# Will this change to a Trainium2 kernel pass its check?

The kernel runs 3 model parts in a row (w2v, aftf, olmo1) on the 8 cores of one Trainium2 chip. It is written with Tile and Bass and kept as a source tree under src/, which a build step joins into one file. The check builds it, runs it in the instruction-level simulator with the race detector on, and compares the outputs with a reference. The source before the change passes.

## The change

~~~diff
--- a/src/common/arena.py
+++ b/src/common/arena.py
@@ -17,7 +17,7 @@
         check(plan)
         base = nc.lookup_mloc(slab).addr
         self.t = {n: nc.alloc_sbuf_tensor_at(n, list(s), t, offset=base + o) for n, (o, s, t, _, _) in plan.items()}
-        for name, shape in (("y0_root", [1280, 1024]), ("y1_root", [512, 1024]), *((f"y2_root{c}", [256, 512]) for c in range(4))):
+        for name, shape in (("y0_root", [1280, 1024]), ("y1_root", [512, 1024]), ("y2_root", [256, 2048])):
             self.t[name] = nc.dram_tensor(name, shape, BF16)
         self.pair = [nc.alloc_psum_tensor(f"pair{i}", [128, 2, 512], F32) for i in range(PAIRS)]
     def __getitem__(self, name):
--- a/src/common/exchange.py
+++ b/src/common/exchange.py
@@ -27,7 +27,7 @@
     cc, sems = K.round
     arrived = next(sems)
     for place, src in parts(0):
-        K.nc.gpsimd.dma_start(out=place, in_=src)
+        K.nc.sync.dma_start(out=place, in_=src)
     for arm in K.tc.SwitchCoreId([mybir.EngineType.Pool], n=128):
         rank = arm.logical % CORES
         if rank:
--- a/src/common/stores.py
+++ b/src/common/stores.py
@@ -6,7 +6,7 @@
     exchange.to_root(K, dst, parts)
 def send_rows(K, dst, src):
     exchange.to_root(K, dst, lambda rank: [(dst[32 * rank : 32 * rank + 32, :], src[:, :])])
-def store(K, out, src, column=0):
+def store(K, out, src):
     with K.tc.If(K.rank == 0):
-        K.nc.sync.dma_start(out=K.outs[out][:, column : column + src.shape[1]], in_=src[:, :])
+        K.nc.sync.dma_start(out=K.outs[out][:, :], in_=src[:, :])
 
--- a/src/olmo1/down.py
+++ b/src/olmo1/down.py
@@ -26,7 +26,7 @@
         s.last(s.act, a["y1T"], a.pair[3])
 def total(K, ch):
     nc, a = K.nc, K.A
-    parts, res, yT, y, ident = a[f"p3_d{ch}"], a["y1T"], a[f"y3T{ch}"], a[f"y3_{ch}"], a["ident"]
+    parts, res, yT, y, ident = a[f"p3_d{ch}"], a["y1T"], a[f"y3T{ch}"], a["y3"], a["ident"]
     with section(K, f"total_olmo1_{ch}") as s:
         ps, rows = a.bank(4)[:, 0:128], a.half(6)[0:32, 0:512]
         nc.tensor.matmul(ps, lhsT=ident[:, :], rhs=res[:, 128 * (ch % 2) : 128 * (ch % 2) + 128], start=True, stop=False)
@@ -37,7 +37,7 @@
         for n in range(4):
             step = nc.tensor.transpose(rows[:, 128 * n : 128 * n + 128], yT[:, 32 * n : 32 * n + 32], ident[:, :])
         s.dve.wait(s.pe.tick(step))
-        s.dve.tick(nc.vector.tensor_copy(y[:, :], rows))
+        s.dve.tick(nc.vector.tensor_copy(y[:, 512 * ch : 512 * ch + 512], rows))
         s.last(s.pe, parts, res, ident, yT)
         s.last(s.dve, y, a.pair[2], a.pair[3])
 
--- a/src/olmo1/plan.py
+++ b/src/olmo1/plan.py
@@ -1,13 +1,13 @@
 from src.common.types import BF16, F32
 KB = 1024
-AT = {"gate00": 0, "gate01": 8, "up00": 46, "up01": 54, "gate10": 86, "gate11": 8, "up10": 16, "up11": 54}
-SPAN = {"gate00": (2, 15), "up00": (2, 15), "gate01": (2, 8), "up01": (2, 8), "gate10": (10, 16), "up10": (11, 16), "gate11": (9, 15), "up11": (9, 15)}
+AT = {"gate00": 0, "gate01": 8, "up00": 46, "up01": 54, "gate10": 16, "gate11": 54, "up10": 8, "up11": 54}
+SPAN = {"gate00": (2, 15), "up00": (2, 15), "gate01": (2, 8), "up01": (2, 8), "gate10": (11, 16), "up10": (9, 16), "gate11": (13, 15), "up11": (9, 12)}
 DOWN = {"dn00": (70, 13), "dn01": (78, 13), "dn10": (165, 16), "dn11": (26, 16)}
 PLAN = {
     **{n: (o * KB, (128, 8, 512), BF16, *SPAN[n]) for n, o in AT.items()},
     **{n: (o * KB, (128, 2, 2048), BF16, since, 17) for n, (o, since) in DOWN.items()},
-    **{f"ft0{i}": ((16 + i) * KB, (128, 512), BF16, 6, 9) for i in range(3)},
-    **{f"ft1{i}": ((62 + i) * KB, (128, 512), BF16, 12, 15) for i in range(3)},
+    **{f"ft0{i}": ((16 + i) * KB, (128, 512), BF16, 6, 8) for i in range(3)},
+    **{f"ft1{i}": ((62 + i) * KB, (128, 512), BF16, 11, 15) for i in range(3)},
     "z3_s": (67 * KB, (128, 8, 32), BF16, 15, 16),
     "z3_d": (135 * KB, (128, 8, 256), BF16, 11, 16),
     **{f"hid3_s{q}": ((62 + q) * KB, (128, 2, 256), BF16, 16, 17) for q in range(4)},
@@ -18,7 +18,7 @@
     **{f"p3_d{ch}": ((127 + 2 * ch) * KB, (128, 8, 128), BF16, 16, 17) for ch in range(4)},
     **{f"y3T{ch}": (67 * KB + 512 + 256 * (ch % 2), (128, 128), BF16, 17, 17) for ch in range(2)},
     **{f"y3T{ch}": (66 * KB + 512 + 256 * (ch % 2), (128, 128), BF16, 17, 17) for ch in (2, 3)},
-    **{f"y3_{ch}": ((121 + ch) * KB, (32, 512), BF16, 17, 17) for ch in range(4)},
+    "y3": (121 * KB, (32, 2048), BF16, 17, 17),
     "vec3": (197 * KB + 320, (128, 16), F32, 0, 15),
     "vec3_b": (197 * KB + 384, (128, 16), BF16, 0, 5),
 }
--- a/src/schedule.py
+++ b/src/schedule.py
@@ -39,7 +39,8 @@
         near.weigh(K)
         qkv.run(K, 0)
         load.residual(K)
-        qkv.run(K, 1, load.second(K) + aftf_load.early(K))
+        qkv.run(K, 1, load.second(K) + olmo1_load.gate_up(K, "up00", "up01", "gate00"))
+        load_(K, "olmo1_0", olmo1_load.gate_up(K, "gate01"))
         aftf_load.vectors(K)
         olmo1_load.vectors(K)
         aftf_load.biases(K)
@@ -53,16 +54,20 @@
         project.columns(K, A)
         gather(K, "hA_d", "hA_s")
         attend.steps(K, both, 4)
-        mlp.run(K, A, range(4), loads=olmo1_load.gate_up(K, "up00", "up01", "gate00", "gate01"))
-        mlp.run(K, A, downs=range(4))
+        fold = olmo1_fold.Fold(K, 0)
+        olmo1_fold.steps(K, fold, 10)
+        mlp.run(K, A, range(4), loads=aftf_load.early(K))
+        mlp.run(K, A, downs=range(4), beside=fold, every=2)
         scatter(K, "pA_d0", "pA_s0")
-        mlp.run(K, A, downs=range(4, 8))
+        mlp.run(K, A, downs=range(4, 8), beside=fold, every=2)
         pA = scatter(K, "pA_d1", "pA_s1", later=True)
         attend.steps(K, both, 5)
+        olmo1_fold.steps(K, fold)
         pA()
         scatter(K, "mixB_d", "mixB_s")
         aftf_load.cast(K)
     with exchange.round_of(K, 6, "x1_d", "hB_d", "mix2_d", "h2_d0", "h2_d1", "y0_root"):
+        load_(K, "olmo1_1", olmo1_load.gate_up(K, "up10", "up11"))
         finish.run(K, A, ("stg2", 0))
         enter.run(K, a["yA"])
         project.matmuls(K, B)
@@ -73,13 +78,14 @@
         x1()
         gather(K, "hB_d", "hB_s")
         near.flip(K)
-        fold = olmo1_fold.Fold(K, 0)
+        fold = olmo1_fold.Fold(K, 1)
         olmo1_fold.steps(K, fold, 4)
         warm.run(K, 40)
         mix.run(K, aftf_load.late(K))
         scatter(K, "mix2_d", "mix2_s")
-        olmo1_fold.steps(K, fold, 8)
+        olmo1_fold.steps(K, fold, 4)
         mlp.run(K, B, (0, 1))
+        load_(K, "olmo1_2", olmo1_load.gate_up(K, "gate10", "gate11"))
         project.matmuls(K, P)
         project.norm(K, P)
         mlp.run(K, B, (2,))
@@ -87,13 +93,10 @@
             project.columns(K, p)
             gather(K, p.hd, p.h)
         stores.send_stripes(K, a["y0_root"], w2v.A.stripes, a["yA"])
-        olmo1_fold.steps(K, fold)
-        load_(K, "olmo1_1", olmo1_load.gate_up(K, "up10", "up11", "gate11"))
+        olmo1_fold.steps(K, fold, 4)
         mlp.run(K, B, (3,), (0, 1))
-    fold = olmo1_fold.Fold(K, 1)
     with exchange.round_of(K, 5, "p2_0_d0", "p2_0_d1", "z3_d", "pB_d0", "pB_d1"):
-        olmo1_fold.steps(K, fold, 4)
-        mlp.run(K, C, range(4), range(4), loads=olmo1_load.gate_up(K, "gate10") + olmo1_load.down(K, "dn00", "dn01"))
+        mlp.run(K, C, range(4), range(4), loads=olmo1_load.down(K, "dn00", "dn01"))
         scatter(K, "p2_0_d0", "p2_0_s0")
         mlp.run(K, C, downs=range(4, 8))
         scatter(K, "p2_0_d1", "p2_0_s1")
@@ -106,15 +109,13 @@
         mlp.run(K, B, downs=(7,))
         mlp.run(K, D, range(4))
         down.residual(K)
-        olmo1_fold.steps(K, fold, 6)
-        mlp.run(K, D, downs=range(8), beside=fold, every=2)
         olmo1_fold.steps(K, fold)
+        mlp.run(K, D, downs=range(8))
         z3()
         scatter(K, "pB_d0", "pB_s0")
         scatter(K, "pB_d1", "pB_s1")
-    load_(K, "olmo1_2", olmo1_load.down(K, "dn10", "dn11"))
-    names = [f"p3_d{c}" for c in range(4)] + [f"y2_root{c}" for c in range(4)]
-    with exchange.round_of(K, 12, "p2_1_d0", "p2_1_d1", "y0_root", "y1_root", *names):
+    load_(K, "olmo1_3", olmo1_load.down(K, "dn10", "dn11"))
+    with exchange.round_of(K, 9, "p2_1_d0", "p2_1_d1", "y0_root", "y1_root", "y2_root", *(f"p3_d{c}" for c in range(4))):
         scatter(K, "p2_1_d0", "p2_1_s0")
         scatter(K, "p2_1_d1", "p2_1_s1")
         for q in range(4):
@@ -131,11 +132,10 @@
         stores.send_stripes(K, a["y1_root"], ((0, 1), (256, 1)), a["y2"])
         for c in range(4):
             down.total(K, c)
-            stores.send_rows(K, a[f"y2_root{c}"], a[f"y3_{c}"])
+        stores.send_rows(K, a["y2_root"], a["y3"])
     stores.store(K, 0, a["y0_root"])
     stores.store(K, 1, a["y1_root"])
-    for c in range(4):
-        stores.store(K, 2, a[f"y2_root{c}"], 512 * c)
+    stores.store(K, 2, a["y2_root"])
 def gather(K, dst, src, later=False):
     return exchange.gather(K, K.A[dst][:, :, :], K.A[src][:, :, :], later)
 def scatter(K, dst, src, later=False):
~~~

## Review

The diff moves the own-part copy in src/common/exchange.py from nc.gpsimd to nc.sync and cuts round 12 to 9. This look starts from that hunk: which semaphore, tick or wait orders the copies and remote sends against their producer and against the readers of the destination, and how does the round count its semaphores?

~~~text
$ cat -n src/common/exchange.py | sed -n '1,80p'
1	from contextlib import contextmanager
2	from concourse import mybir
3	from concourse.replica_groups import get_cc_xor_peer_info
4	from src.common.section import whole
5	from src.common.types import CORES, GROUPS
6	@contextmanager
7	def round_of(K, transfers, *filled):
8	    outs = [whole(K.A[n]) for n in filled]
9	    with K.tc.collective(replica_groups=GROUPS, shared_outs=outs, sems=transfers) as cc:
10	        K.round = (cc, iter(cc.sems))
11	        yield
12	        assert next(K.round[1], None) is None, "the round has transfers left"
13	def send(K, dst, src, later, **how):
14	    cc, sems = K.round
15	    arrived = next(sems)
16	    with K.nc.named_scope("send_" + src.tensor.name):
17	        inc = cc.remote_dma_broadcast_einops(dst, src, remote_sem=arrived, **how)
18	        if later:
19	            return lambda: cc.wait_inc(arrived, inc, acquire=[dst], block_collective=True)
20	        cc.wait_inc(arrived, inc, acquire=[dst])
21	def gather(K, dst, src, later=False):
22	    flat = src if len(src.shape) == 2 else src.rearrange("p k t -> p (k t)")
23	    return send(K, dst, flat, later, repeat="R p c -> S p R c")
24	def scatter(K, dst, src, later=False):
25	    return send(K, dst, src, later, rearrange="R p S c -> S p R c")
26	def to_root(K, dst, parts):
27	    cc, sems = K.round
28	    arrived = next(sems)
29	    for place, src in parts(0):
30	        K.nc.gpsimd.dma_start(out=place, in_=src)
31	    for arm in K.tc.SwitchCoreId([mybir.EngineType.Pool], n=128):
32	        rank = arm.logical % CORES
33	        if rank:
34	            peer = get_cc_xor_peer_info(arm.logical, rank)
35	            for place, src in parts(rank):
36	                cc.remote_dma(place, src, remote_sem=arrived, pid=peer.peer_pid, routing_id=peer.peer_routing_id, dma_engine_mask=peer.peer_dma_mask)
37	        else:
38	            masks = [get_cc_xor_peer_info(arm.logical + r, r).peer_dma_mask for r in range(1, CORES)]
39	            cc.wait_entry_barrier(synchronizes=[whole(dst)])
40	            cc.wait_inc(arrived, len(parts(0)) * sum(m.bit_count() for m in masks), acquire=[whole(dst)])
~~~

Lines 29-40 show that the own part is a plain DMA and the remote parts count on arrived; line 12 asserts that every round semaphore is used. The lines did not show what orders the DMA against its producer. This look opens the schedule from the diff: in which order do the moved folds, loads and sends stand?

~~~text
$ cat -n src/schedule.py | sed -n '1,80p'
1	from src.aftf import enter, mix, near
2	from src.aftf import groups as aftf_groups
3	from src.aftf import load as aftf_load
4	from src.aftf import plan as aftf_plan
5	from src.common import arena, consts, exchange, finish, mlp, project, stores, warm
6	from src.common.context import Kernel
7	from src.olmo1 import down, gateup
8	from src.olmo1 import enter as olmo1_enter
9	from src.olmo1 import fold as olmo1_fold
10	from src.olmo1 import load as olmo1_load
11	from src.olmo1 import plan as olmo1_plan
12	from src.w2v import attend, load, qkv
13	from src.w2v import enter as w2v_enter
14	from src.w2v import config as w2v
15	from src.w2v import plan as w2v_plan
16	from src.w2v.groups import GROUP
17	PLAN = {**consts.PLAN, **w2v_plan.PLAN, **aftf_plan.PLAN, **olmo1_plan.PLAN}
18	def run(tc, ins, outs):
19	    nc = tc.nc
20	    with nc.sbuf_tensor("arena", [128, arena.SIZE // 4], arena.F32) as slab:
21	        K = Kernel(tc, ins, outs, arena.Arena(nc, slab, PLAN))
22	        with tc.manual_schedule():
23	            stages(K)
24	def stages(K):
25	    a, load_ = K.A, K.stream.issue
26	    A, B, (C, D), P = GROUP["A"], GROUP["B"], aftf_groups.STRIPES, aftf_groups.PROJECT
27	    load_(K, "first", load.first(K))
28	    K.read_rank()
29	    load.norm_vectors(K)
30	    consts.make(K)
31	    load_(K, "heads", load.entered(K) + load.heads(K) + aftf_load.positions(K) + load.kept(K))
32	    load.other_vectors(K)
33	    with exchange.round_of(K, 6, "h0_1", "mixA_d", "mixB_d", "hA_d", "pA_d0", "pA_d1"):
34	        load.cast(K, 0, 16)
35	        w2v_enter.run(K)
36	        gather(K, "h0_1", "h0_s")
37	        load.biases(K)
38	        load.cast(K, 16, 39)
39	        near.weigh(K)
40	        qkv.run(K, 0)
41	        load.residual(K)
42	        qkv.run(K, 1, load.second(K) + aftf_load.early(K))
43	        aftf_load.vectors(K)
44	        olmo1_load.vectors(K)
45	        aftf_load.biases(K)
46	        both = attend.Attend(K, (w2v.A, w2v.B))
47	        attend.steps(K, both, 12)
48	        scatter(K, "mixA_d", "mixA_s")
49	        olmo1_load.cast(K)
50	        attend.steps(K, both, 4)
51	        project.matmuls(K, A)
52	        project.norm(K, A)
53	        project.columns(K, A)
54	        gather(K, "hA_d", "hA_s")
55	        attend.steps(K, both, 4)
56	        mlp.run(K, A, range(4), loads=olmo1_load.gate_up(K, "up00", "up01", "gate00", "gate01"))
57	        mlp.run(K, A, downs=range(4))
58	        scatter(K, "pA_d0", "pA_s0")
59	        mlp.run(K, A, downs=range(4, 8))
60	        pA = scatter(K, "pA_d1", "pA_s1", later=True)
61	        attend.steps(K, both, 5)
62	        pA()
63	        scatter(K, "mixB_d", "mixB_s")
64	        aftf_load.cast(K)
65	    with exchange.round_of(K, 6, "x1_d", "hB_d", "mix2_d", "h2_d0", "h2_d1", "y0_root"):
66	        finish.run(K, A, ("stg2", 0))
67	        enter.run(K, a["yA"])
68	        project.matmuls(K, B)
69	        project.columns(K, aftf_groups.ENTER)
70	        x1 = gather(K, "x1_d", "x1_s", later=True)
71	        project.norm(K, B)
72	        project.columns(K, B)
73	        x1()
74	        gather(K, "hB_d", "hB_s")
75	        near.flip(K)
76	        fold = olmo1_fold.Fold(K, 0)
77	        olmo1_fold.steps(K, fold, 4)
78	        warm.run(K, 40)
79	        mix.run(K, aftf_load.late(K))
80	        scatter(K, "mix2_d", "mix2_s")
~~~

Lines 42-64 place the loads handed to qkv.run(K, 1) and the A phase; line 80 is the last line shown, so the later rounds' counts remain partly unread. The diff replaces aftf_load.early by gate_up there and moves both Folds earlier. This look opens src/olmo1/fold.py for both: how many steps has a Fold, which tiles and banks does each read or write, and what waits?

~~~text
$ cat -n src/olmo1/fold.py | sed -n '1,70p'
1	from src.common.section import section
2	from src.common.types import ALU
3	class Fold:
4	    def __init__(self, K, c):
5	        self.K, self.c, self.i, self.scaled, self.added = K, c, 0, [], []
6	        self.todo = [(w, k) for w in ("up", "gate") for k in range(8)]
7	    def into(self, s, _):
8	        self.s = s
9	    def step(self):
10	        if self.i < len(self.todo):
11	            self.scaled.append(self.scale(*self.todo[self.i]))
12	        if 0 < self.i <= len(self.todo):
13	            self.add(*self.todo[self.i - 1])
14	        self.i += 1
15	    def scale(self, w, k):
16	        s, a, nc = self.s, self.K.A, self.K.nc
17	        high, g, t = a[f"{w}{self.c}1"], a["vec3"], a[f"ft{self.c}{self.i % 3}"]
18	        s.last(s.dve, high, g, t)
19	        s.dve.wait(*self.added[-2:-1])
20	        return s.dve.tick(nc.vector.tensor_scalar(out=t[:, :], in0=high[:, k, :], scalar1=g[:, 8 + k : 9 + k], scalar2=None, op0=ALU.mult))
21	    def add(self, w, k):
22	        s, a, nc = self.s, self.K.A, self.K.nc
23	        low, g, t = a[f"{w}{self.c}0"], a["vec3"], a[f"ft{self.c}{(self.i - 1) % 3}"]
24	        s.dve.wait(self.scaled[self.i - 1])
25	        s.last(s.dve, low, g, t)
26	        self.added.append(s.dve.tick(nc.vector.scalar_tensor_tensor(out=low[:, k, :], in0=low[:, k, :], scalar=g[:, k : k + 1], in1=t[:, :], op0=ALU.mult, op1=ALU.add)))
27	def steps(K, fold, n=None):
28	    left = len(fold.todo) + 1 - fold.i
29	    n = left if n is None else min(n, left)
30	    if not n:
31	        return
32	    with section(K, f"fold{fold.c}{fold.i}") as s:
33	        fold.into(s, None)
34	        for _ in range(n):
35	            fold.step()
~~~

The moved gate_up and early lists in the diff need the arena's own check. This look opens src/common/arena.py from its hunk: what does check(plan) refuse, how do offsets and since/until phases decide whether two tiles may share bytes, and does it see the real order of instructions or just the plan's numbers?

~~~text
$ cat -n src/common/arena.py | sed -n '1,60p'
1	from src.common.types import BF16, F32
2	SIZE = 207 * 1024
3	PAIRS = 4
4	def width(shape, dtype):
5	    n = 4 if dtype == F32 else 2
6	    for d in shape[1:]:
7	        n *= d
8	    return n
9	def check(plan):
10	    rows = [(o, o + width(s, t), a, b, n) for n, (o, s, t, a, b) in plan.items()]
11	    for i, (lo, hi, a, b, n) in enumerate(rows):
12	        assert hi <= SIZE and lo % 32 == 0, f"{n} ends at {hi}"
13	        for lo2, hi2, a2, b2, n2 in rows[:i]:
14	            assert hi <= lo2 or hi2 <= lo or b < a2 or b2 < a, f"{n} and {n2} share bytes in stages {max(a, a2)}..{min(b, b2)}"
15	class Arena:
16	    def __init__(self, nc, slab, plan):
17	        check(plan)
18	        base = nc.lookup_mloc(slab).addr
19	        self.t = {n: nc.alloc_sbuf_tensor_at(n, list(s), t, offset=base + o) for n, (o, s, t, _, _) in plan.items()}
20	        for name, shape in (("y0_root", [1280, 1024]), ("y1_root", [512, 1024]), *((f"y2_root{c}", [256, 512]) for c in range(4))):
21	            self.t[name] = nc.dram_tensor(name, shape, BF16)
22	        self.pair = [nc.alloc_psum_tensor(f"pair{i}", [128, 2, 512], F32) for i in range(PAIRS)]
23	    def __getitem__(self, name):
24	        return self.t[name]
25	    def bank(self, i):
26	        return self.pair[i // 2][:, i % 2, :]
27	    def half(self, i):
28	        return self.pair[i // 2][:, i % 2, :].bitcast(BF16)
~~~

fold.py 6-16 gives 17 steps, up k 0-7 before gate k 0-7; arena.py 13-14 shows that check compares offsets and plan stages, never instruction order. Hazard: early tiles, ft1 at 62-64 KB, gate10 at 16, up10 at 8, gate11 over up11 at 54. Following aftf_load.early from the diff, which tiles in src/aftf/plan.py share those bytes, and until when?

~~~text
$ cat -n src/aftf/plan.py | sed -n '1,60p'
1	from src.common.types import BF16, F32
2	KB = 1024
3	PLAN = {
4	    "pos": (42 * KB, (128, 4, 512), BF16, 0, 9),
5	    "nearT": (156 * KB + 256, (128, 1280), BF16, 0, 10),
6	    "wq2": (22 * KB, (128, 8, 128), BF16, 0, 10),
7	    "wk2": (24 * KB, (128, 8, 128), BF16, 0, 10),
8	    "wv2": (20 * KB, (128, 8, 128), BF16, 0, 10),
9	    "wup2": (26 * KB, (128, 8, 512), BF16, 0, 14),
10	    "wdn2": (34 * KB, (128, 4, 1024), BF16, 0, 14),
11	    "wo2": (70 * KB, (128, 8, 1024), BF16, 8, 12),
12	    "x1_s": (123 * KB + 512, (128, 8, 64), BF16, 8, 10),
13	    "x1_d": (135 * KB, (128, 8, 512), BF16, 7, 10),
14	    "heT": (62 * KB, (128, 512), BF16, 10, 10),
15	    "hvT": (63 * KB, (128, 512), BF16, 10, 10),
16	    "sig": (64 * KB, (128, 512), BF16, 10, 10),
17	    "heN": (65 * KB, (128, 4, 128), BF16, 10, 10),
18	    "hvN": (66 * KB, (128, 4, 128), BF16, 10, 10),
19	    "rden": (114 * KB, (128, 512), F32, 10, 10),
20	    "mix2_s": (119 * KB, (128, 8, 64), BF16, 10, 12),
21	    "mix2_d": (120 * KB, (128, 8, 64), BF16, 10, 12),
22	    "xC": (110 * KB, (64, 1024), F32, 8, 15),
23	    "zg2": (205 * KB, (64, 1024), BF16, 8, 15),
24	    **{f"h2_s{h}": (124 * KB + 512 + 512 * h, (128, 8, 32), BF16, 12, 14) for h in range(2)},
25	    **{f"h2_d{h}": ((127 + 4 * h) * KB, (128, 8, 256), BF16, 10, 14) for h in range(2)},
26	    **{f"hid2_{h}": ((155 + 2 * h) * KB, (128, 4, 256), BF16, 14, 14) for h in range(2)},
27	    **{f"p2_{h}_s{j}": ((165 + 8 * h + 2 * j) * KB, (128, 8, 128), BF16, 14, 15) for h in range(2) for j in range(2)},
28	    **{f"p2_{h}_d{j}": ((169 + 8 * h + 2 * j) * KB, (128, 8, 128), BF16, 10, 15) for h in range(2) for j in range(2)},
29	    "y2": (42 * KB, (64, 1024), BF16, 15, 17),
30	    "bo2": (199 * KB, (64, 1024), BF16, 5, 8),
31	    "bd2": (201 * KB, (64, 1024), BF16, 5, 15),
32	    "vec2": (197 * KB + 160, (128, 40), F32, 0, 15),
33	    "vec2_b": (198 * KB, (128, 40), BF16, 0, 7),
34	    "stg2": (197 * KB + 512, (128, 3, 16), F32, 4, 15),
35	    "negmax": (198 * KB + 512, (128, 8), F32, 0, 10),
36	    "bkrow": (198 * KB + 128, (1, 128), BF16, 0, 10),
37	}
~~~

The schedule passes lists from load functions to K.stream.issue, and fold.py records readers with s.last; the printed lines did not show how a load waits for the former owner. This look greps src for the stream and the section class: where are issue, last and whole defined?

~~~text
$ grep -rnE 'class |def (issue|last|whole|section|early|late|gate_up|down|free|cast|vectors|steps|matmuls|run)\b|dma_start|tile_release|tile_pool|stream' src
src/olmo1/gateup.py:18:                    K.stream.put(K, s, loads, full)
src/olmo1/fold.py:3:class Fold:
src/olmo1/fold.py:27:def steps(K, fold, n=None):
src/olmo1/enter.py:4:def run(K, y):
src/olmo1/load.py:1:def vectors(K):
src/olmo1/load.py:3:    nc.sync.dma_start(out=s[:, :].rearrange("p (h k) -> p h k", h=2), in_=K.ins["olmo1_g_m"][:].rearrange("(h p k) -> p h k", h=2, k=8))
src/olmo1/load.py:4:def cast(K):
src/olmo1/load.py:6:def gate_up(K, *names):
src/olmo1/load.py:13:def down(K, *names):
src/schedule.py:18:def run(tc, ins, outs):
src/schedule.py:25:    a, load_ = K.A, K.stream.issue
src/common/warm.py:2:def run(K, n):
src/common/section.py:3:def whole(t):
src/common/section.py:5:class Clock:
src/common/section.py:17:class Section:
src/common/section.py:23:    def free(self, mark, *tensors):
src/common/section.py:25:    def last(self, clock, *tensors):
src/common/section.py:35:def section(K, name):
src/common/arena.py:15:class Arena:
src/common/stream.py:3:class Stream:
src/common/stream.py:15:            K.nc.sync.dma_start(out=dst, in_=src).then_inc(sem, 16)
src/common/stream.py:18:    def issue(self, K, name, loads):
src/common/mlp.py:6:class Banks:
src/common/mlp.py:31:def down(K, s, p, banks, tiles):
src/common/mlp.py:47:def run(K, p, ups=(), downs=(), beside=None, loads=(), every=1):
src/common/mlp.py:56:                    K.stream.put(K, s, loads, (s.pe, 1))
src/common/project.py:4:def matmuls(K, p):
src/common/finish.py:3:def run(K, p, stats=None):
src/common/exchange.py:30:        K.nc.gpsimd.dma_start(out=place, in_=src)
src/common/context.py:4:from src.common.stream import Stream
src/common/context.py:6:class Kernel:
src/common/context.py:12:    stream: Any = None
src/common/context.py:16:        self.stream = Stream(self.tc)
src/common/stores.py:11:        K.nc.sync.dma_start(out=K.outs[out][:, column : column + src.shape[1]], in_=src[:, :])
src/aftf/mix.py:27:def run(K, loads=()):
src/aftf/mix.py:33:        K.stream.put(K, s, loads, full)
src/aftf/enter.py:5:def run(K, x):
src/aftf/load.py:2:from src.common.stream import blocked, folded
src/aftf/load.py:3:def vectors(K):
src/aftf/load.py:6:        nc.sync.dma_start(out=s[:, c : c + n], in_=i["aftf_" + name][:].rearrange("(p k) -> p k", k=n))
(62 lines in all)
~~~

aftf/plan.py 14-16 put heT, hvT, sig at 62, 63, 64 KB in stage 10, where the diff's ft10-ft12 lie, planned from 11, while Fold 1 now takes 4 steps before mix.run; ft0 at 16-18 KB meets none of that file's tiles. From the grep, src/aftf/mix.py 27 is that run: does it write these three between Fold 1's step 3 and step 4?

~~~text
$ cat -n src/aftf/mix.py | sed -n '1,75p'
1	from src.aftf.config import BQ, BV
2	from src.aftf.near import columns
3	from src.common.section import section
4	from src.common.types import ACTF, ALU, AX
5	def project(K, s, bank, w, bias_row=None):
6	    nc, a = K.nc, K.A
7	    x = a["x1_d"][:, :, :].rearrange("p r (k h i) -> p k h r i", k=8, h=2)
8	    ps = a.bank(bank)
9	    if bias_row is not None:
10	        nc.tensor.matmul(ps, lhsT=bias_row, rhs=a["ones"][:, :], start=True, stop=False)
11	    for k in range(8):
12	        step = nc.tensor.matmul(ps, lhsT=a[w][:, k, :], rhs=x[:, k], start=k == 0 and bias_row is None, stop=k == 7)
13	    return ps, s.pe.tick(step)
14	def flip(K, s, ps, src, dst, ready):
15	    nc = K.nc
16	    s.pe.wait(ready)
17	    for r in range(4):
18	        step = nc.tensor.transpose(ps[:, 128 * r : 128 * r + 128], src[:, 128 * r : 128 * r + 128], K.A["ident"][:, :])
19	    s.dve.wait(s.pe.tick(step))
20	    return s.dve.tick(nc.vector.tensor_copy(dst[:, :, :], ps.rearrange("p (r f) -> p r f", r=4)))
21	def weigh(K, s, bank, src, ready):
22	    nc = K.nc
23	    s.pe.wait(ready)
24	    for r in range(4):
25	        step = nc.tensor.matmul(K.A.bank(bank)[:, 128 * r : 512], lhsT=src[:, r, :], rhs=K.A["nearT"][:, columns(r)], start=r == 0, stop=r == 3, skip_group_check=True)
26	    return s.pe.tick(step)
27	def run(K, loads=()):
28	    nc, a = K.nc, K.A
29	    vec, m = a["vec2"], a["negmax"]
30	    heT, hvT, sig, heN, hvN, rden = (a[n] for n in ("heT", "hvT", "sig", "heN", "hvN", "rden"))
31	    with section(K, "mix") as s:
32	        k, full = project(K, s, 0, "wk2", a["bkrow"][:, :])
33	        K.stream.put(K, s, loads, full)
34	        s.dve.wait(full)
35	        top = s.dve.tick(nc.vector.tensor_reduce(out=m[:, 4:5], in_=k, axis=AX.X, op=ALU.max, negate=True))
36	        s.act.wait(top)
37	        heavy = s.act.tick(nc.scalar.activation(out=heT[:, :], in_=k, func=ACTF.Exp, bias=m[:, 4:5], scale=1.0))
38	        v, full = project(K, s, 1, "wv2")
39	        s.dve.wait(full, heavy)
40	        both = s.dve.tick(nc.vector.scalar_tensor_tensor(out=hvT[:, :], in0=v, scalar=vec[:, BV : BV + 1], in1=heT[:, :], op0=ALU.add, op1=ALU.mult))
41	        he = flip(K, s, a.half(3)[:, 0:512], heT, heN, heavy)
42	        q, full = project(K, s, 2, "wq2")
43	        s.act.wait(full)
44	        gate = s.act.tick(nc.scalar.activation(out=sig[:, :], in_=q, func=ACTF.Sigmoid, bias=vec[:, BQ : BQ + 1], scale=1.0))
45	        hv = flip(K, s, a.half(0)[:, 0:512], hvT, hvN, both)
46	        s.dve.wait(weigh(K, s, 4, heN, he))
47	        s.dve.wait(s.dve.tick(nc.vector.reciprocal(rden[:, :], a.bank(4))), gate)
48	        part = s.dve.tick(nc.vector.tensor_tensor(out=rden[:, :], in0=rden[:, :], in1=sig[:, :], op=ALU.mult))
49	        s.dve.wait(weigh(K, s, 5, hvN, hv), part)
50	        dst = a["mix2_s"][:, :, :].rearrange("p s (h i) -> p h s i", h=2)
51	        for h in range(2):
52	            two = lambda t: t[:, 256 * h : 256 * h + 256].rearrange("p (s i) -> p s i", i=32)
53	            step = nc.vector.tensor_tensor(out=dst[:, h], in0=two(rden), in1=two(a.bank(5)), op=ALU.mult)
54	        s.dve.tick(step)
55	        s.last(s.pe, a["x1_d"], a["wk2"], a["wv2"], a["wq2"], a["bkrow"], a["ones"], a["ident"], a["nearT"])
56	        s.last(s.dve, heT, hvT, sig, heN, hvN, rden, a["mix2_s"], vec, m, *a.pair[0:3])
57	        s.last(s.act, heT, sig, vec, m, a.pair[1])
~~~

The grep showed Section at src/common/section.py 17, with free and last at 23 and 25, but not what they do. This look opens it: when one section writes bytes that an earlier section touched under another tensor name, what makes it wait, and does anything preserve or protect a value that a later section still reads?

~~~text
$ cat -n src/common/section.py | sed -n '1,60p'
1	from contextlib import contextmanager
2	ENGINES = ("tensor", "scalar", "vector", "gpsimd")
3	def whole(t):
4	    return t[tuple(slice(None) for _ in t.shape)]
5	class Clock:
6	    def __init__(self, section, engine, sem):
7	        self.section, self.engine, self.sem, self.n, self.seen = section, engine, sem, 0, {}
8	    def tick(self, step):
9	        step.then_inc(self.sem, 1)
10	        self.n += 1
11	        return self, self.n
12	    def wait(self, *marks):
13	        for clock, n in marks:
14	            if clock.section is self.section and self.seen.get(clock, 0) < n:
15	                self.seen[clock] = n
16	                self.engine.wait_ge(clock.sem, n)
17	class Section:
18	    def __init__(self, nc, sems, done):
19	        self.done, self.at_end, self.loads = done, {}, {}
20	        self.sp = Clock(self, nc.sync, None)
21	        self.clocks = [Clock(self, getattr(nc, e), sem) for e, sem in zip(ENGINES, sems)]
22	        self.pe, self.act, self.dve, self.pool = self.clocks
23	    def free(self, mark, *tensors):
24	        self.done.setdefault((mark[0].sem, mark[1]), []).extend(map(whole, tensors))
25	    def last(self, clock, *tensors):
26	        for t in tensors:
27	            self.at_end[clock, t.name] = t
28	    def close(self):
29	        for (clock, _), t in self.at_end.items():
30	            self.free((clock, clock.n), t)
31	        for c in self.clocks:
32	            if c.n:
33	                self.done.setdefault((c.sem, c.n), [])
34	@contextmanager
35	def section(K, name):
36	    done = {}
37	    with K.nc.named_scope(name), K.tc.tile_critical(name=name, done=done):
38	        s = Section(K.nc, K.sems, done)
39	        yield s
40	        s.close()
~~~

mix.py 37, 40 and 44 write heT, hvT, sig, and section.py 14 skips waits across sections, preserving no value. Fold 1's step 4 then reads ft10 (fold.py 23: (4-1)%3=0, 62 KB) after heT took it. Following tile_critical in section.py 37, what does lib/concourse do with a read of bytes owned by another tensor?

~~~text
$ grep -rnE 'stale|overwritten by|another tensor|uninitiali[sz]ed (read|memory|sbuf)|read of un|clobber|overlapping (tensor|alloc)|never written|not written|read before' lib/concourse
(library or docs, not printed)
~~~

The hazard list besides ft10 is the moved loads: early now goes through mlp.run, gate_up through qkv.run and issue. The grep put Stream at src/common/stream.py 3. This look opens it: on which queue and semaphore does a load go, and what orders it after the former owner of its bytes?

~~~text
$ cat -n src/common/stream.py | sed -n '1,50p'
1	from src.common.section import section, whole
2	RING = 8
3	class Stream:
4	    def __init__(self, tc):
5	        self.ring = [tc.alloc_semaphore(f"load{i}") for i in range(RING)]
6	        self.turn = 0
7	    def put(self, K, s, loads, *marks):
8	        s.sp.wait(*marks)
9	        for tensor, dst, src in loads:
10	            sem = self.ring[self.turn % RING]
11	            n = s.loads.get(sem.num, 0)
12	            if self.turn >= RING:
13	                K.nc.sync.wait_ge(sem, n)
14	            s.loads[sem.num] = n + 16
15	            K.nc.sync.dma_start(out=dst, in_=src).then_inc(sem, 16)
16	            s.done.setdefault((sem, n + 16), []).append(whole(tensor))
17	            self.turn += 1
18	    def issue(self, K, name, loads):
19	        with section(K, "load_" + name) as s:
20	            self.put(K, s, loads)
21	def folded(K, name, src, k=8):
22	    t = K.A[name]
23	    return t, whole(t), K.ins[src][:, :].rearrange("(p k) n -> p k n", k=k)
24	def blocked(K, name, src):
25	    t = K.A[name]
26	    return t, whole(t), K.ins[src][:, :].rearrange("(k p) n -> p k n", p=128)
~~~

Early is the list that the diff moves behind aftf_load.vectors, olmo1_load.vectors and aftf_load.biases; the grep put vectors at src/aftf/load.py 3. This look opens that file: which tiles does early fill, and do biases, which run before the new place, or cast read one of them before it is loaded?

~~~text
$ cat -n src/aftf/load.py | sed -n '1,50p'
1	from src.aftf.config import BA, BK, BM, BQ, BUP, BV, GA, GM
2	from src.common.stream import blocked, folded
3	def vectors(K):
4	    nc, i, s = K.nc, K.ins, K.A["vec2_b"]
5	    for name, c, n in (("g_a", GA, 8), ("b_a", BA, 8), ("b_q", BQ, 1), ("b_k", BK, 1), ("b_v", BV, 1), ("g_m", GM, 8), ("b_m", BM, 8)):
6	        nc.sync.dma_start(out=s[:, c : c + n], in_=i["aftf_" + name][:].rearrange("(p k) -> p k", k=n))
7	    nc.sync.dma_start(out=s[:, BUP : BUP + 4], in_=i["aftf_b_mup"][:].rearrange("(j p) -> p j", p=128), allow_slow_non_contiguous=True)
8	    nc.sync.dma_start(out=K.A["bkrow"][:, :], in_=i["aftf_b_k"][:].unsqueeze(0))
9	def cast(K):
10	    K.nc.gpsimd.tensor_copy(K.A["vec2"][:, 0:39], K.A["vec2_b"][:, 0:39])
11	def biases(K):
12	    nc, i = K.nc, K.ins
13	    nc.sync.dma_start(out=K.A["bo2"][:, :], in_=i["aftf_b_o"][:].unsqueeze(0).broadcast_to([64, 1024]))
14	    nc.sync.dma_start(out=K.A["bd2"][:, :], in_=i["aftf_b_mdown"][:].unsqueeze(0).broadcast_to([64, 1024]))
15	def positions(K):
16	    return [blocked(K, "pos", "aftf_pos")]
17	def early(K):
18	    return [
19	        *(folded(K, f"w{n}2", "aftf_w_" + n) for n in "kvq"),
20	        folded(K, "wup2", "aftf_w_mup"),
21	        blocked(K, "wdn2", "aftf_w_mdown"),
22	    ]
23	def late(K):
24	    return [blocked(K, "wo2", "aftf_w_o")]
~~~

stream.py 12-16 put loads on nc.sync with ring semaphores; load.py 17-22 fill wk2, wv2, wq2, wup2, wdn2, none used by biases or cast. The shown lines of the lib grep gave no rule for a read of bytes another tensor has taken. Does lib/concourse/bass_interp.py track ownership of SBUF bytes and report such a read?

~~~text
$ grep -rnE 'owner|uninit|poison|shadow|NaN|last_writ|written by|alias|different tensor|other tensor' lib/concourse/bass_interp.py
(library or docs, not printed)
~~~

The shown lines of the last look did not settle whether bass_interp.py tracks which tensor owns SBUF bytes. Step 4 of Fold 1 reads ft10 after heT was written at the same 62 KB, by definition a read of another tensor's bytes. Will the check report that, or merely wrong outputs?

## Verdict

1. The diff moves both Folds earlier. Fold(K, 1) now takes 4 steps before mix.run and resumes after it; Fold 0 stood there before, with ft00-ft02 at 16-18 KB, where src/aftf/plan.py places nothing.
2. ft10-ft12 lie at 62, 63, 64 KB. aftf/plan.py 14-16 put heT, hvT, sig there in stage 10. The diff starts ft1 at stage 11, so arena.py 14 accepts it, but check compares stage numbers, not instruction order.
3. Steps 0-3 scale k 0-3; k=3 goes into ft1 index 3%3=0, ft10. They add k 0-2 only (fold.py 10-13). mix.py 37 then writes heT over ft10. Step 4 adds k=3 from ft10 (fold.py 23, 26), so up10 row 3 receives exponentials.
4. fold.py 24 cannot help: section.py 14 skips marks of an earlier section, and ordering after heT would not restore the bytes. This hazard fires.
5. gate11 over up11 at 54 KB: the 8 steps read all up11 rows by step 7, before load olmo1_2. Closed as to order of issue; stream.py 16 registers the load.
6. Transfers: 12-3=9 matches one y2_root send instead of four. Closed.
7. The nc.sync copy in exchange.py 30, the early gate_up bytes against src/w2v tiles, and the late early list in mlp.run stay open, likely harmless: biases and cast read none of its tiles.
8. Step 3 weighs most: a bad read, though wrong values is the near alternative.

Forecast: bad read.

## The check

~~~text
tile_stack_w2v_aftf_olmo1.py: 37 modules, 1232 lines
E   concourse.bass_interp.WorkerFailure: Worker process crashed during simulation: 1 (exit code 1), 2 (exit code 1), 3 (exit code 1), 4 (exit code 1), 5 (exit code 1), 6 (exit code 1), 7 (exit code 1), 8 (exit code 1)
E   Worker 1 raised RuntimeError: Attempt to read data for sbuf tensor timed_kernel/ft10_216 (id: 129) accessed memory that's potentially conflicting with
E     - timed_kernel/heT_169 (debug: Some(OpDebugInfo(OpDebugInfoData { op_name: None, tensorizer_id: None, filename: Some("tile_stack_w2v_aftf_olmo1.py"), lineno: Some(396), bass_funcname: Some("common_arena__Arena.__init__"), kernel_name: Some("test_tile_stack_w2v_aftf_olmo1:timed_kernel"), 
E    [len(self.mem_ids) = 155]
E   caused by RuntimeError: in instruction I-1774: OpDebugInfo(OpDebugInfoData { op_name: None, tensorizer_id: None, filename: Some("tile_stack_w2v_aftf_olmo1.py"), lineno: Some(742), bass_funcname: Some("olmo1_fold__Fold.add"), kernel_name: Some("test_tile_stack_w2v_aftf_olmo1:timed_kernel/fold14"), 
E   (The other workers' errors are in this exception's `raised`, and on stderr.)
1 failed
~~~

## Finding the cause

The message names ft10 in Fold.add of section fold14, bytes last written as heT: step 4 after mix. The diff moves gate10 from 86 to 16 KB, so 86-94 KB loses its old owner in stages 10-16. Which tiles of src/w2v/plan.py start at or span 86-89 KB, and in which stages?

~~~text
$ grep -rnE 'KB.*BF16|KB.*F32|KB, \(|AT = |SPAN|[0-9]+ \* KB' src/w2v/plan.py
4:    **{f"xt{t}": ((46 + 2 * t) * KB, (128, 1024), BF16, 0, 0) for t in range(5)},
5:    "xe1": (56 * KB, (80, 1024), BF16, 0, 0),
6:    "h0_s": (58 * KB, (128, 8, 80), BF16, 0, 1),
8:    "h0_1": (10 * KB, (128, 8, 640), BF16, 0, 1),
9:    "wq1": (121 * KB, (128, 8, 128), BF16, 0, 1),
10:    "wk1": (123 * KB, (128, 8, 128), BF16, 0, 1),
11:    "wv1": (125 * KB, (128, 8, 128), BF16, 0, 1),
12:    "vT": (190 * KB, (128, 640), BF16, 1, 1),
13:    "qA": (135 * KB, (128, 512), BF16, 1, 6),
14:    "qB": (136 * KB, (128, 768), BF16, 1, 6),
15:    "kT": (137 * KB + 512, (128, 1280), BF16, 1, 6),
16:    "v": (140 * KB, (128, 10, 128), BF16, 1, 6),
17:    "p0": (142 * KB + 512, (128, 640), BF16, 2, 6),
18:    "p1": (142 * KB + 1792, (128, 640), BF16, 2, 6),
19:    "p2": (142 * KB + 3072, (128, 640), BF16, 2, 6),
20:    "p3": (142 * KB + 4352, (128, 640), BF16, 2, 6),
21:    **{f"pT{i}": ((181 * KB, 147 * KB + 512)[i // 2] + 4480 * (i % 2), (128, 5, 448), BF16, 2, 6) for i in range(4)},
22:    "wo1": (70 * KB, (128, 8, 1024), BF16, 0, 7),
23:    "wup1": (86 * KB, (128, 8, 512), BF16, 0, 9),
24:    "wdn1": (94 * KB, (128, 4, 1024), BF16, 0, 11),
25:    "xA": (102 * KB, (64, 1024), F32, 0, 8),
26:    "xB": (106 * KB, (96, 1024), F32, 0, 13),
27:    "xAb": (110 * KB, (64, 1024), BF16, 0, 1),
28:    "xBb": (112 * KB, (96, 1024), BF16, 0, 1),
29:    "mixA_s": (114 * KB, (128, 8, 64), BF16, 2, 4),
30:    "mixA_d": (115 * KB, (128, 8, 64), BF16, 0, 4),
31:    "mixB_s": (116 * KB, (128, 8, 96), BF16, 3, 7),
32:    "mixB_d": (117 * KB + 512, (128, 8, 96), BF16, 0, 7),
33:    "hA_s": (121 * KB, (128, 8, 64), BF16, 4, 6),
34:    "hB_s": (122 * KB, (128, 8, 96), BF16, 7, 9),
35:    "hA_d": (127 * KB, (128, 8, 512), BF16, 0, 6),
36:    "hB_d": (143 * KB, (128, 8, 768), BF16, 7, 9),
37:    "hidA": (159 * KB, (128, 4, 512), BF16, 6, 6),
38:    "hidB": (159 * KB, (128, 4, 768), BF16, 9, 11),
39:    **{f"pA_s{h}": (165 * KB + 4096 * h, (128, 8, 256), BF16, 6, 8) for h in range(2)},
40:    **{f"pA_d{h}": (173 * KB + 4096 * h, (128, 8, 256), BF16, 0, 8) for h in range(2)},
41:    **{f"pB_s{h}": (181 * KB + 6144 * h, (128, 8, 384), BF16, 11, 13) for h in range(2)},
42:    **{f"pB_d{h}": (143 * KB + 6144 * h, (128, 8, 384), BF16, 11, 13) for h in range(2)},
43:    "yA": (193 * KB, (64, 1024), BF16, 8, 10),
44:    "yB": (195 * KB, (96, 1024), BF16, 13, 14),
(48 lines in all)
~~~

The changed schedule decides the order around Fold 1; the first read before the change stopped at line 80. This look reads the changed lines of src/schedule.py around mix.run and the rounds after it: which calls stand before the first four Fold 1 steps, and which between them and the last ones?

~~~text
$ cat -n src/schedule.py | sed -n '65,143p'
65	        olmo1_fold.steps(K, fold)
66	        pA()
67	        scatter(K, "mixB_d", "mixB_s")
68	        aftf_load.cast(K)
69	    with exchange.round_of(K, 6, "x1_d", "hB_d", "mix2_d", "h2_d0", "h2_d1", "y0_root"):
70	        load_(K, "olmo1_1", olmo1_load.gate_up(K, "up10", "up11"))
71	        finish.run(K, A, ("stg2", 0))
72	        enter.run(K, a["yA"])
73	        project.matmuls(K, B)
74	        project.columns(K, aftf_groups.ENTER)
75	        x1 = gather(K, "x1_d", "x1_s", later=True)
76	        project.norm(K, B)
77	        project.columns(K, B)
78	        x1()
79	        gather(K, "hB_d", "hB_s")
80	        near.flip(K)
81	        fold = olmo1_fold.Fold(K, 1)
82	        olmo1_fold.steps(K, fold, 4)
83	        warm.run(K, 40)
84	        mix.run(K, aftf_load.late(K))
85	        scatter(K, "mix2_d", "mix2_s")
86	        olmo1_fold.steps(K, fold, 4)
87	        mlp.run(K, B, (0, 1))
88	        load_(K, "olmo1_2", olmo1_load.gate_up(K, "gate10", "gate11"))
89	        project.matmuls(K, P)
90	        project.norm(K, P)
91	        mlp.run(K, B, (2,))
92	        for p in (C, D):
93	            project.columns(K, p)
94	            gather(K, p.hd, p.h)
95	        stores.send_stripes(K, a["y0_root"], w2v.A.stripes, a["yA"])
96	        olmo1_fold.steps(K, fold, 4)
97	        mlp.run(K, B, (3,), (0, 1))
98	    with exchange.round_of(K, 5, "p2_0_d0", "p2_0_d1", "z3_d", "pB_d0", "pB_d1"):
99	        mlp.run(K, C, range(4), range(4), loads=olmo1_load.down(K, "dn00", "dn01"))
100	        scatter(K, "p2_0_d0", "p2_0_s0")
101	        mlp.run(K, C, downs=range(4, 8))
102	        scatter(K, "p2_0_d1", "p2_0_s1")
103	        mlp.run(K, B, downs=(2, 3, 4), beside=fold, every=2)
104	        finish.run(K, C, ("stg2", 2))
105	        olmo1_enter.run(K, a["y2"])
106	        mlp.run(K, B, downs=(5, 6))
107	        olmo1_enter.columns(K)
108	        z3 = gather(K, "z3_d", "z3_s", later=True)
109	        mlp.run(K, B, downs=(7,))
110	        mlp.run(K, D, range(4))
111	        down.residual(K)
112	        olmo1_fold.steps(K, fold)
113	        mlp.run(K, D, downs=range(8))
114	        z3()
115	        scatter(K, "pB_d0", "pB_s0")
116	        scatter(K, "pB_d1", "pB_s1")
117	    load_(K, "olmo1_3", olmo1_load.down(K, "dn10", "dn11"))
118	    with exchange.round_of(K, 9, "p2_1_d0", "p2_1_d1", "y0_root", "y1_root", "y2_root", *(f"p3_d{c}" for c in range(4))):
119	        scatter(K, "p2_1_d0", "p2_1_s0")
120	        scatter(K, "p2_1_d1", "p2_1_s1")
121	        for q in range(4):
122	            gateup.quarter(K, q)
123	        for c in range(2):
124	            down.part(K, c)
125	            scatter(K, f"p3_d{c}", f"p3_s{c}")
126	        finish.run(K, B)
127	        stores.send_stripes(K, a["y0_root"], w2v.B.stripes, a["yB"])
128	        for c in range(2, 4):
129	            down.part(K, c)
130	            scatter(K, f"p3_d{c}", f"p3_s{c}")
131	        finish.run(K, D)
132	        stores.send_stripes(K, a["y1_root"], ((0, 1), (256, 1)), a["y2"])
133	        for c in range(4):
134	            down.total(K, c)
135	        stores.send_rows(K, a["y2_root"], a["y3"])
136	    stores.store(K, 0, a["y0_root"])
137	    stores.store(K, 1, a["y1_root"])
138	    stores.store(K, 2, a["y2_root"])
139	def gather(K, dst, src, later=False):
140	    return exchange.gather(K, K.A[dst][:, :, :], K.A[src][:, :, :], later)
141	def scatter(K, dst, src, later=False):
142	    return exchange.scatter(K, K.A[dst][:, :, :], K.A[src][:, :, :], later)
~~~

w2v/plan.py 23 keeps wup1 on 86-94 KB, and B's ups still run at schedule lines 87-97, so that space is taken. Only ft10 is pending across mix: step 3 scales into it, step 4 adds it. Does src/olmo1/plan.py leave a free kilobyte near 67-70 KB for it?

~~~text
$ cat -n src/olmo1/plan.py | sed -n '1,30p'
1	from src.common.types import BF16, F32
2	KB = 1024
3	AT = {"gate00": 0, "gate01": 8, "up00": 46, "up01": 54, "gate10": 16, "gate11": 54, "up10": 8, "up11": 54}
4	SPAN = {"gate00": (2, 15), "up00": (2, 15), "gate01": (2, 8), "up01": (2, 8), "gate10": (11, 16), "up10": (9, 16), "gate11": (13, 15), "up11": (9, 12)}
5	DOWN = {"dn00": (70, 13), "dn01": (78, 13), "dn10": (165, 16), "dn11": (26, 16)}
6	PLAN = {
7	    **{n: (o * KB, (128, 8, 512), BF16, *SPAN[n]) for n, o in AT.items()},
8	    **{n: (o * KB, (128, 2, 2048), BF16, since, 17) for n, (o, since) in DOWN.items()},
9	    **{f"ft0{i}": ((16 + i) * KB, (128, 512), BF16, 6, 8) for i in range(3)},
10	    **{f"ft1{i}": ((62 + i) * KB, (128, 512), BF16, 11, 15) for i in range(3)},
11	    "z3_s": (67 * KB, (128, 8, 32), BF16, 15, 16),
12	    "z3_d": (135 * KB, (128, 8, 256), BF16, 11, 16),
13	    **{f"hid3_s{q}": ((62 + q) * KB, (128, 2, 256), BF16, 16, 17) for q in range(4)},
14	    "sg0": (193 * KB, (128, 256), F32, 16, 16),
15	    "sg1": (194 * KB, (128, 256), F32, 16, 16),
16	    "y1T": (66 * KB, (128, 256), BF16, 15, 17),
17	    **{f"p3_s{ch}": ((102, 104, 114, 116)[ch] * KB, (128, 8, 128), BF16, 17, 17) for ch in range(4)},
18	    **{f"p3_d{ch}": ((127 + 2 * ch) * KB, (128, 8, 128), BF16, 16, 17) for ch in range(4)},
19	    **{f"y3T{ch}": (67 * KB + 512 + 256 * (ch % 2), (128, 128), BF16, 17, 17) for ch in range(2)},
20	    **{f"y3T{ch}": (66 * KB + 512 + 256 * (ch % 2), (128, 128), BF16, 17, 17) for ch in (2, 3)},
21	    "y3": (121 * KB, (32, 2048), BF16, 17, 17),
22	    "vec3": (197 * KB + 320, (128, 16), F32, 0, 15),
23	    "vec3_b": (197 * KB + 384, (128, 16), BF16, 0, 5),
24	}
~~~

A new home for ft10 must also be free of the tiles of the other plans. The list of src/w2v/plan.py above left line 7 and everything after line 44 unshown, and consts.PLAN is unread. This look greps src for the remaining offsets: which tile of any plan starts between 60 and 70 KB or between 40 and 46 KB?

~~~text
$ grep -rnE '\(?\b(4[0-5]|6[0-9])( \+ [^)]*\)?|\)?) \* KB|"(ident|ones|nearT|vec1|h1_|stg1|b[a-z]+1)[^"]*": |KB = |: \((0|[0-9]+ \+)' src
src/olmo1/plan.py:2:KB = 1024
src/olmo1/plan.py:10:    **{f"ft1{i}": ((62 + i) * KB, (128, 512), BF16, 11, 15) for i in range(3)},
src/olmo1/plan.py:11:    "z3_s": (67 * KB, (128, 8, 32), BF16, 15, 16),
src/olmo1/plan.py:13:    **{f"hid3_s{q}": ((62 + q) * KB, (128, 2, 256), BF16, 16, 17) for q in range(4)},
src/olmo1/plan.py:16:    "y1T": (66 * KB, (128, 256), BF16, 15, 17),
src/olmo1/plan.py:19:    **{f"y3T{ch}": (67 * KB + 512 + 256 * (ch % 2), (128, 128), BF16, 17, 17) for ch in range(2)},
src/olmo1/plan.py:20:    **{f"y3T{ch}": (66 * KB + 512 + 256 * (ch % 2), (128, 128), BF16, 17, 17) for ch in (2, 3)},
src/common/consts.py:2:KB = 1024
src/common/consts.py:4:    "ident": (203 * KB, (128, 128), BF16, 0, 17),
src/common/consts.py:7:    "ones": (204 * KB, (1, 512), BF16, 0, 17),
src/common/consts.py:8:    "ident_f": (64 * KB + 512, (128, 128), F32, 0, 0),
src/aftf/plan.py:2:KB = 1024
src/aftf/plan.py:4:    "pos": (42 * KB, (128, 4, 512), BF16, 0, 9),
src/aftf/plan.py:5:    "nearT": (156 * KB + 256, (128, 1280), BF16, 0, 10),
src/aftf/plan.py:14:    "heT": (62 * KB, (128, 512), BF16, 10, 10),
src/aftf/plan.py:15:    "hvT": (63 * KB, (128, 512), BF16, 10, 10),
src/aftf/plan.py:16:    "sig": (64 * KB, (128, 512), BF16, 10, 10),
src/aftf/plan.py:17:    "heN": (65 * KB, (128, 4, 128), BF16, 10, 10),
src/aftf/plan.py:18:    "hvN": (66 * KB, (128, 4, 128), BF16, 10, 10),
src/aftf/plan.py:29:    "y2": (42 * KB, (64, 1024), BF16, 15, 17),
src/w2v/plan.py:2:KB = 1024
src/w2v/plan.py:7:    "h0_0": (0, (128, 8, 640), BF16, 0, 1),
src/w2v/plan.py:45:    "vec1_b": (199 * KB, (128, 40), BF16, 0, 1),
src/w2v/plan.py:46:    "vec1": (197 * KB, (128, 40), F32, 0, 13),
src/w2v/plan.py:47:    "bo1": (66 * KB, (96, 1024), BF16, 0, 1),
src/w2v/plan.py:48:    "bd1": (68 * KB, (96, 1024), BF16, 0, 13),
src/w2v/plan.py:49:    "st1": (62 * KB + 512, (128, 6, 16), F32, 0, 1),
src/w2v/plan.py:50:    "stg1": (197 * KB + 768, (128, 2, 16), F32, 4, 13),
src/w2v/plan.py:51:    "att1": (63 * KB, (128, 20, 4), F32, 2, 6),
src/w2v/plan.py:52:    "zg": (64 * KB, (96, 1024), BF16, 4, 7),
~~~

The pos tile of aftf/plan.py 4 holds 42-46 KB until stage 9, and y2 takes 42-44 KB from stage 15; 44-46 KB is the other candidate for ft10. This look greps for the readers of pos: does any of them run after the schedule's line 80, near.flip?

~~~text
$ grep -rnE '"pos"|"heN"|"wup1"|"wdn2"|"nearT"' src
src/aftf/mix.py:25:        step = nc.tensor.matmul(K.A.bank(bank)[:, 128 * r : 512], lhsT=src[:, r, :], rhs=K.A["nearT"][:, columns(r)], start=r == 0, stop=r == 3, skip_group_check=True)
src/aftf/mix.py:30:    heT, hvT, sig, heN, hvN, rden = (a[n] for n in ("heT", "hvT", "sig", "heN", "hvN", "rden"))
src/aftf/mix.py:55:        s.last(s.pe, a["x1_d"], a["wk2"], a["wv2"], a["wq2"], a["bkrow"], a["ones"], a["ident"], a["nearT"])
src/aftf/groups.py:8:        wdn="wdn2", ps=f"p2_{h}_s", pd=f"p2_{h}_d", x="xC", y="y2",
src/aftf/near.py:8:    pos, m = a["pos"], a["negmax"]
src/aftf/near.py:20:    pos, nearT = a["pos"], a["nearT"]
src/aftf/plan.py:4:    "pos": (42 * KB, (128, 4, 512), BF16, 0, 9),
src/aftf/plan.py:5:    "nearT": (156 * KB + 256, (128, 1280), BF16, 0, 10),
src/aftf/plan.py:10:    "wdn2": (34 * KB, (128, 4, 1024), BF16, 0, 14),
src/aftf/plan.py:17:    "heN": (65 * KB, (128, 4, 128), BF16, 10, 10),
src/aftf/load.py:16:    return [blocked(K, "pos", "aftf_pos")]
src/aftf/load.py:21:        blocked(K, "wdn2", "aftf_w_mdown"),
src/w2v/groups.py:8:        after="bd1", banks=banks, hd=f"h{n}_d", wup="wup1", hid="hid" + n, bup=BUP, wdn="wdn1", ps=f"p{n}_s", pd=f"p{n}_d", y="y" + n, at=0,
src/w2v/plan.py:23:    "wup1": (86 * KB, (128, 8, 512), BF16, 0, 9),
src/w2v/load.py:22:    return [blocked(K, "wo1", "w2v_w_o"), folded(K, "wup1", "w2v_w_up"), blocked(K, "wdn1", "w2v_w_down")]
~~~

The lists show pos at 42-46 KB read in src/aftf/near.py (lines 8, 20), y2 of 2 KB at 42 from stage 15, and nothing else starting at 44-45; 67 KB meets z3_s, written before the last steps. Does near.py give pos to s.last, and is near.flip its last reader?

~~~text
$ cat -n src/aftf/near.py | sed -n '1,45p'
1	from src.common.section import section
2	from src.common.types import ACTF, ALU, AX
3	def columns(r):
4	    start = (0, 512, 896, 1152)[r]
5	    return slice(start, start + 512 - 128 * r)
6	def weigh(K):
7	    nc, a = K.nc, K.A
8	    pos, m = a["pos"], a["negmax"]
9	    with section(K, "near") as s:
10	        for t in range(4):
11	            s.act.wait(s.dve.tick(nc.vector.tensor_reduce(out=m[:, t : t + 1], in_=pos[:, t, :], axis=AX.X, op=ALU.max, negate=True)))
12	            ready = s.act.tick(nc.scalar.activation(out=pos[:, t, :], in_=pos[:, t, :], func=ACTF.Exp, bias=m[:, t : t + 1], scale=1.0))
13	            diag = pos[:, t, 128 * t : 128 * t + 128]
14	            s.pool.wait(ready)
15	            s.pool.tick(nc.gpsimd.affine_select(out=diag, in_=diag, pattern=[[-1, 128]], compare_op=ALU.is_ge, fill=0.0, base=0, channel_multiplier=1))
16	        s.last(s.act, m)
17	        s.last(s.pool, pos)
18	def flip(K):
19	    nc, a = K.nc, K.A
20	    pos, nearT = a["pos"], a["nearT"]
21	    with section(K, "near_flip") as s:
22	        emptied = []
23	        for r in range(4):
24	            ps = a.half(6 + r % 2)
25	            s.pe.wait(*emptied[r - 2 : r - 1])
26	            for t in range(r, 4):
27	                step = nc.tensor.transpose(ps[:, 128 * t : 128 * t + 128], pos[:, t, 128 * r : 128 * r + 128], a["ident"][:, :])
28	            s.dve.wait(s.pe.tick(step))
29	            emptied.append(s.dve.tick(nc.vector.tensor_copy(nearT[:, columns(r)], ps[:, 128 * r : 512])))
30	        s.last(s.pe, pos, a["ident"])
31	        s.last(s.dve, nearT, a.pair[3])
~~~

near.py 30 registers pos with s.last on pe in near_flip, called at schedule line 80 and its last reader, so in the order of the schedule the last use of pos stands before the first steps of Fold 1 at line 82. Does the kernel pass when ft10, the one scaled tile carried across mix, lies at 44 KB from stage 10 to 15?

The message names a read of ft10 in Fold.add, section fold14, where bytes were last written as heT. Fold is a pipeline: step i scales row i and adds row i-1. Schedule line 82 runs steps 0-3 of Fold 1 before mix.run, leaving row 3 scaled in ft10 (3%3=0) but not yet added. src/olmo1/plan.py 10 puts ft10 at 62 KB, where aftf/plan.py 14 puts heT; mix.py 37 overwrites it. Step 4, at line 86, then adds row 3 from ft10. The change set this off by moving Fold 1 in place of Fold 0 around mix and stating stage 11 for ft1. ft11 and ft12 are already added before mix and are rewritten afterwards.

~~~diff
--- a/src/olmo1/plan.py
+++ b/src/olmo1/plan.py
@@ -7,7 +7,7 @@
     **{n: (o * KB, (128, 8, 512), BF16, *SPAN[n]) for n, o in AT.items()},
     **{n: (o * KB, (128, 2, 2048), BF16, since, 17) for n, (o, since) in DOWN.items()},
     **{f"ft0{i}": ((16 + i) * KB, (128, 512), BF16, 6, 8) for i in range(3)},
-    **{f"ft1{i}": ((62 + i) * KB, (128, 512), BF16, 11, 15) for i in range(3)},
+    **{f"ft1{i}": ((44, 63, 64)[i] * KB, (128, 512), BF16, (10, 11, 11)[i], 15) for i in range(3)},
     "z3_s": (67 * KB, (128, 8, 32), BF16, 15, 16),
     "z3_d": (135 * KB, (128, 8, 256), BF16, 11, 16),
     **{f"hid3_s{q}": ((62 + q) * KB, (128, 2, 256), BF16, 16, 17) for q in range(4)},
~~~

The build should accept the plan, since pos ends in stage 9 and y2 ends below 44 KB. The read of ft10 in fold14 should find its own bytes, the fold order stays as changed, and the kernel likely passes; a second fault hidden behind this one remains possible.

~~~text
tile_stack_w2v_aftf_olmo1.py: 37 modules, 1232 lines
Relative error of output 0 in the simulator: 3.564e-03
Relative error of output 1 in the simulator: 4.761e-03
Relative error of output 2 in the simulator: 5.818e-03
1 passed
~~~

## Why

Fold in src/olmo1/fold.py scales row i in one step and adds it in the next. The change runs steps 0-3 of Fold 1 before mix.run, so row 3 waits in ft10, at 62 KB. src/aftf/mix.py line 37 writes heT at the same address; step 4 then reads ft10. The failing run names this read: ft10 in Fold.add, section fold14, conflicting with heT. The function check in src/common/arena.py let the two share bytes because their declared stages do not overlap: ft10 from 11, heT in 10. Moving ft10 alone to 44 KB, declared from stage 10, with the order kept, passed.

In these versions, a scaled row carried across mix failed when its tile shared bytes with heT, and held when it lay elsewhere: ft00 at 16 KB before the change, ft10 at 44 KB after the repair.

Read before the verdict: src/common/exchange.py:1-80, src/schedule.py:1-80, src/olmo1/fold.py:1-70, src/common/arena.py:1-60, src/aftf/plan.py:1-60, src/aftf/mix.py:1-75, src/common/section.py:1-60, src/common/stream.py:1-50, src/aftf/load.py:1-50.
